# Will this change to a Trainium2 kernel pass its check?

The kernel runs 3 model parts in a row (w2v, aftf, olmo1) on the 8 cores of one Trainium2 chip. It is written with Tile and Bass and kept as a source tree under src/, which a build step joins into one file. The check builds it, runs it in the instruction-level simulator with the race detector on, and compares the outputs with a reference. The source before the change passes.

## The change

~~~diff
--- a/src/common/mlp.py
+++ b/src/common/mlp.py
@@ -44,16 +44,16 @@
             s.last(e, out, a.pair[3])
             banks.give(e.tick(copy(out[:, r0 : r0 + nr, T * (j % 4) : T * (j % 4) + T], ps.rearrange("p (s t) -> p s t", t=T))))
             yield
-def run(K, p, ups=(), downs=(), beside=None, loads=()):
+def run(K, p, ups=(), downs=(), beside=None, loads=(), each=1):
     a = K.A
     with section(K, f"mlp_{p.hid}_{len(ups)}{len(downs)}") as s:
         banks = Banks(K, s)
         if beside:
             beside.into(s, (4,))
-        for other, steps in ((None, up(K, s, p, banks, ups)), (beside, down(K, s, p, banks, downs))):
+        for steps in (up(K, s, p, banks, ups), down(K, s, p, banks, downs)):
             for _ in steps:
                 if banks.i == 1:
                     K.stream.put(K, s, loads, (s.pe, 1))
-                if other:
-                    other.step()
+                for _ in range(each if beside else 0):
+                    beside.step()
 
--- a/src/olmo1/enter.py
+++ b/src/olmo1/enter.py
@@ -1,6 +1,5 @@
 from src.common import norms
 from src.common.section import section
-from src.common.types import ALU
 from src.olmo1.config import EPS
 def run(K, y):
     nc, a = K.nc, K.A
@@ -13,7 +12,7 @@
         s.last(s.pool, a["power"])
 def columns(K):
     nc, a = K.nc, K.A
-    z, z3, vec = a["zg2"], a["z3_s"], a["vec3"]
+    z, z3 = a["zg2"], a["z3_s"]
     x = z[0:32, :].rearrange("p (f k) -> p f k", k=8)
     with section(K, "columns_olmo1") as s:
         for half, clock in enumerate((s.dve, s.act)):
@@ -21,13 +20,9 @@
             for k in range(4):
                 step = nc.tensor.transpose(ps[:, 32 * k : 32 * k + 32], x[:, :, 4 * half + k], a["ident"][0:32, 0:32])
             clock.wait(s.pe.tick(step))
-            for k in range(8):
-                c, src = 8 * (k // 4) + 4 * half + k % 4, ps[:, 32 * (k % 4) : 32 * (k % 4) + 32]
-                if half:
-                    step = nc.scalar.mul(z3[:, c, :], src, vec[:, c : c + 1])
-                else:
-                    step = nc.vector.tensor_scalar(out=z3[:, c, :], in0=src, scalar1=vec[:, c : c + 1], scalar2=None, op0=ALU.mult)
-            s.free(clock.tick(step), z3, a.pair[2], vec)
+            copy = (nc.vector.tensor_copy, nc.scalar.copy)[half]
+            step = copy(z3[:, 4 * half : 4 * half + 4, :], ps[:, 0:128].rearrange("p (k t) -> p k t", k=4))
+            s.free(clock.tick(step), z3, a.pair[2])
         for h in range(2):
             step = nc.vector.tensor_copy(a["y2c"][:, 4 * h : 4 * h + 4, :].rearrange("p s n -> p (s n)"), a["y2"][0:32, :])
         s.dve.tick(step)
--- /dev/null
+++ b/src/olmo1/fold.py
@@ -0,0 +1,22 @@
+from src.common.types import ACTF, ALU
+class Fold:
+    def __init__(self, K, c):
+        self.K, self.c, self.i, self.added = K, c, 0, []
+        self.todo = [(w, k) for w in ("up", "gate") for k in range(8)]
+    def into(self, s, _):
+        self.s, self.added = s, []
+    def step(self):
+        if self.i == len(self.todo):
+            return
+        (w, k), a, s = self.todo[self.i], self.K.A, self.s
+        low, high, g, t = a[f"{w}{self.c}0"], a[f"{w}{self.c}1"], a["vec3"], a[f"ft{self.c}{self.i % 2}"]
+        nc = self.K.nc
+        s.act.wait(*self.added[-2:-1])
+        done = s.act.tick(nc.scalar.activation(out=t[:, :], in_=high[:, k, :], func=ACTF.Copy, scale=g[:, 8 + k : 9 + k]))
+        s.dve.wait(done)
+        step = nc.vector.scalar_tensor_tensor(out=low[:, k, :], in0=low[:, k, :], scalar=g[:, k : k + 1], in1=t[:, :], op0=ALU.mult, op1=ALU.add)
+        self.added.append(s.dve.tick(step))
+        s.last(s.act, high, g, t)
+        s.last(s.dve, low, g, t)
+        self.i += 1
+
--- a/src/olmo1/gateup.py
+++ b/src/olmo1/gateup.py
@@ -8,11 +8,11 @@
         for j in range(2):
             ps, sg = a.pair[(2 * q + j) % 4], a[f"sg{j}"]
             for i, w in enumerate(("gate", "up")):
-                for c in range(16):
-                    piece = a[f"{w}{half}{c // 8}"]
-                    lhsT = piece[:, c % 8, :].rearrange("p (m j) -> p m j", j=4)[:, :, 2 * (q % 2) + j]
+                for c in range(8):
+                    piece = a[f"{w}{half}0"]
+                    lhsT = piece[:, c, :].rearrange("p (m j) -> p m j", j=4)[:, :, 2 * (q % 2) + j]
                     s.last(s.pe, piece)
-                    step = nc.tensor.matmul(ps[:, i, 0:256], lhsT=lhsT, rhs=z[:, :, 32 * c : 32 * c + 32], start=c == 0, stop=c == 15)
+                    step = nc.tensor.matmul(ps[:, i, 0:256], lhsT=lhsT, rhs=z[:, :, 32 * c : 32 * c + 32], start=c == 0, stop=c == 7)
                 full = s.pe.tick(step)
                 if s.pe.n == 1:
                     K.stream.put(K, s, loads, full)
--- a/src/olmo1/plan.py
+++ b/src/olmo1/plan.py
@@ -2,18 +2,20 @@
 KB = 1024
 AT = {"gate00": 0, "gate01": 8, "up00": 46, "up01": 54, "gate10": 86, "gate11": 94, "up10": 16, "up11": 114}
 SINCE = {"gate10": 10, "gate11": 12, "up10": 11, "up11": 13}
-DOWN = {"dn00": (70, 13), "dn01": (78, 13), "dn10": (26, 15), "dn11": (165, 16)}
+DOWN = {"dn00": (70, 13), "dn01": (78, 13), "dn10": (26, 15), "dn11": (156, 16)}
 PLAN = {
     **{n: (o * KB, (128, 8, 512), BF16, SINCE.get(n, 2), 15 if o < 16 else 16) for n, o in AT.items()},
     **{n: (o * KB, (128, 4, 4, 256), BF16, since, 17) for n, (o, since) in DOWN.items()},
-    "z3_s": (67 * KB, (128, 16, 32), BF16, 15, 16),
-    "z3_d": (135 * KB, (128, 8, 512), BF16, 11, 16),
+    **{f"ft0{i}": ((16 + 2 * i) * KB, (128, 512), F32, 6, 6) for i in range(2)},
+    **{f"ft1{i}": ((62 + 2 * i) * KB, (128, 512), F32, 12, 15) for i in range(2)},
+    "z3_s": (67 * KB, (128, 8, 32), BF16, 15, 16),
+    "z3_d": (135 * KB, (128, 8, 256), BF16, 11, 16),
     "sel": (44 * KB, (32, 224), BF16, 14, 17),
     "sel_f": (45 * KB, (32, 224), F32, 14, 14),
     "y2c": (102 * KB, (32, 8, 256), BF16, 15, 16),
     "res3": (122 * KB, (32, 8, 256), BF16, 15, 17),
     **{f"hid3_s{q}": ((62 + q) * KB, (128, 2, 256), BF16, 16, 17) for q in range(4)},
-    **{f"hid3_d{q}": ((127, 156, 0, 8)[q] * KB, (128, 8, 512), BF16, 16, 17) for q in range(4)},
+    **{f"hid3_d{q}": ((127, 165, 0, 8)[q] * KB, (128, 8, 512), BF16, 16, 17) for q in range(4)},
     "sg0": (193 * KB, (128, 256), F32, 16, 16),
     "sg1": (194 * KB, (128, 256), F32, 16, 16),
     **{f"y3_{i}": (66 * KB + 512 * i, (128, 256), BF16, 17, 17) for i in range(2)},
--- a/src/schedule.py
+++ b/src/schedule.py
@@ -6,6 +6,7 @@
 from src.common.context import Kernel
 from src.olmo1 import down, gateup
 from src.olmo1 import enter as olmo1_enter
+from src.olmo1 import fold as olmo1_fold
 from src.olmo1 import load as olmo1_load
 from src.olmo1 import plan as olmo1_plan
 from src.w2v import attend, load, qkv
@@ -46,22 +47,24 @@
         both = attend.Attend(K, (w2v.A, w2v.B))
         attend.steps(K, both, 12)
         scatter(K, "mixA_d", "mixA_s")
+        olmo1_load.cast(K)
         attend.steps(K, both, 4)
         project.matmuls(K, A)
         project.norm(K, A)
         project.columns(K, A)
         gather(K, "hA_d", "hA_s")
+        load_(K, "olmo1_0", olmo1_load.gate_up(K, "gate00", "gate01", "up00", "up01"))
         attend.steps(K, both, 4)
-        mlp.run(K, A, range(4), loads=olmo1_load.gate_up(K, "gate00", "gate01", "up00", "up01"))
-        mlp.run(K, A, downs=range(4))
+        fold = olmo1_fold.Fold(K, 0)
+        mlp.run(K, A, range(4), beside=fold, each=2)
+        mlp.run(K, A, downs=range(4), beside=fold)
         scatter(K, "pA_d0", "pA_s0")
-        mlp.run(K, A, downs=range(4, 8))
+        mlp.run(K, A, downs=range(4, 8), beside=fold)
         pA = scatter(K, "pA_d1", "pA_s1", later=True)
         attend.steps(K, both, 5)
         pA()
         scatter(K, "mixB_d", "mixB_s")
         aftf_load.cast(K)
-        olmo1_load.cast(K)
     with exchange.round_of(K, 6, "x1_d", "hB_d", "mix2_d", "h2_d0", "h2_d1", "y0_root"):
         finish.run(K, A, ("stg2", 0))
         enter.run(K, a["yA"])
@@ -75,39 +78,41 @@
         warm.run(K, 40)
         mix.run(K, aftf_load.late(K))
         scatter(K, "mix2_d", "mix2_s")
-        mlp.run(K, B, range(3))
+        mlp.run(K, B, (0, 1), loads=olmo1_load.gate_up(K, "up10"))
         project.matmuls(K, P)
         project.norm(K, P)
-        mlp.run(K, B, (3,))
+        mlp.run(K, B, (2,))
         for p in (C, D):
             project.columns(K, p)
             gather(K, p.hd, p.h)
         stores.send_stripes(K, a["y0_root"], w2v.A.stripes, a["yA"])
-        mlp.run(K, B, downs=(0, 1, 2, 3))
-    with exchange.round_of(K, 3, "p2_0_d0", "p2_0_d1", "z3_d"):
-        mlp.run(K, C, range(4), range(4), loads=olmo1_load.gate_up(K, "gate10", "up10", "up11") + olmo1_load.down(K, "dn00", "dn01"))
+        mlp.run(K, B, (3,), (0, 1))
+    with exchange.round_of(K, 5, "p2_0_d0", "p2_0_d1", "z3_d", "pB_d0", "pB_d1"):
+        mlp.run(K, C, range(4), range(4), loads=olmo1_load.gate_up(K, "gate10", "up11"))
         scatter(K, "p2_0_d0", "p2_0_s0")
         mlp.run(K, C, downs=range(4, 8))
         scatter(K, "p2_0_d1", "p2_0_s1")
-        mlp.run(K, D, range(4))
+        mlp.run(K, B, downs=(2, 3, 4))
         finish.run(K, C, ("stg2", 2))
         olmo1_enter.run(K, a["y2"])
-        mlp.run(K, B, downs=(4, 5))
+        mlp.run(K, B, downs=(5, 6))
         olmo1_enter.columns(K)
         z3 = gather(K, "z3_d", "z3_s", later=True)
-        mlp.run(K, B, downs=(6, 7))
-        mlp.run(K, D, downs=range(8))
+        mlp.run(K, B, downs=(7,))
+        fold = olmo1_fold.Fold(K, 1)
+        mlp.run(K, D, range(4), beside=fold, loads=olmo1_load.gate_up(K, "gate11"))
         z3()
-        load_(K, "olmo1_late", olmo1_load.gate_up(K, "gate11") + olmo1_load.down(K, "dn10"))
-    with exchange.round_of(K, 7, "hid3_d0", "hid3_d1", "pB_d0", "pB_d1", "p2_1_d0", "p2_1_d1", "res3"):
-        gateup.quarter(K, 0)
-        gather(K, "hid3_d0", "hid3_s0")
         scatter(K, "pB_d0", "pB_s0")
         scatter(K, "pB_d1", "pB_s1")
-        gateup.quarter(K, 1, olmo1_load.down(K, "dn11"))
+    with exchange.round_of(K, 5, "hid3_d0", "hid3_d1", "p2_1_d0", "p2_1_d1", "res3"):
+        gateup.quarter(K, 0, olmo1_load.down(K, "dn00", "dn01"))
+        gather(K, "hid3_d0", "hid3_s0")
+        gateup.quarter(K, 1)
         gather(K, "hid3_d1", "hid3_s1")
+        mlp.run(K, D, downs=range(8), beside=fold, each=2)
         scatter(K, "p2_1_d0", "p2_1_s0")
         scatter(K, "p2_1_d1", "p2_1_s1")
+        load_(K, "olmo1_late", olmo1_load.down(K, "dn10", "dn11"))
         scatter(K, "res3", "y2c")
         down.selector(K)
     with exchange.round_of(K, 6, "hid3_d2", "hid3_d3", "y0_root", "y1_root", "y2_root0", "y2_root1"):
~~~

## Review

The change folds vec3 into OLMo1 weights, moves tiles in src/olmo1/plan.py and shifts steps and sends within and between the rounds of src/schedule.py. What do the first round in src/schedule.py and the second as far as line 80 contain before the change?

~~~text
$ cat -n src/schedule.py | sed -n '1,80p'
1	from src.aftf import enter, mix, near
2	from src.aftf import groups as aftf_groups
3	from src.aftf import load as aftf_load
4	from src.aftf import plan as aftf_plan
5	from src.common import arena, consts, exchange, finish, mlp, project, stores, warm
6	from src.common.context import Kernel
7	from src.olmo1 import down, gateup
8	from src.olmo1 import enter as olmo1_enter
9	from src.olmo1 import load as olmo1_load
10	from src.olmo1 import plan as olmo1_plan
11	from src.w2v import attend, load, qkv
12	from src.w2v import enter as w2v_enter
13	from src.w2v import config as w2v
14	from src.w2v import plan as w2v_plan
15	from src.w2v.groups import GROUP
16	PLAN = {**consts.PLAN, **w2v_plan.PLAN, **aftf_plan.PLAN, **olmo1_plan.PLAN}
17	def run(tc, ins, outs):
18	    nc = tc.nc
19	    with nc.sbuf_tensor("arena", [128, arena.SIZE // 4], arena.F32) as slab:
20	        K = Kernel(tc, ins, outs, arena.Arena(nc, slab, PLAN))
21	        with tc.manual_schedule():
22	            stages(K)
23	def stages(K):
24	    a, load_ = K.A, K.stream.issue
25	    A, B, (C, D), P = GROUP["A"], GROUP["B"], aftf_groups.STRIPES, aftf_groups.PROJECT
26	    load_(K, "first", load.first(K))
27	    K.read_rank()
28	    load.norm_vectors(K)
29	    consts.make(K)
30	    load_(K, "heads", load.entered(K) + load.heads(K) + aftf_load.positions(K) + load.kept(K))
31	    load.other_vectors(K)
32	    with exchange.round_of(K, 6, "h0_1", "mixA_d", "mixB_d", "hA_d", "pA_d0", "pA_d1"):
33	        load.cast(K, 0, 16)
34	        w2v_enter.run(K)
35	        gather(K, "h0_1", "h0_s")
36	        load.biases(K)
37	        load.cast(K, 16, 39)
38	        near.weigh(K)
39	        qkv.run(K, 0)
40	        near.flip(K)
41	        load.residual(K)
42	        qkv.run(K, 1, load.second(K) + aftf_load.early(K))
43	        aftf_load.vectors(K)
44	        olmo1_load.vectors(K)
45	        aftf_load.biases(K)
46	        both = attend.Attend(K, (w2v.A, w2v.B))
47	        attend.steps(K, both, 12)
48	        scatter(K, "mixA_d", "mixA_s")
49	        attend.steps(K, both, 4)
50	        project.matmuls(K, A)
51	        project.norm(K, A)
52	        project.columns(K, A)
53	        gather(K, "hA_d", "hA_s")
54	        attend.steps(K, both, 4)
55	        mlp.run(K, A, range(4), loads=olmo1_load.gate_up(K, "gate00", "gate01", "up00", "up01"))
56	        mlp.run(K, A, downs=range(4))
57	        scatter(K, "pA_d0", "pA_s0")
58	        mlp.run(K, A, downs=range(4, 8))
59	        pA = scatter(K, "pA_d1", "pA_s1", later=True)
60	        attend.steps(K, both, 5)
61	        pA()
62	        scatter(K, "mixB_d", "mixB_s")
63	        aftf_load.cast(K)
64	        olmo1_load.cast(K)
65	    with exchange.round_of(K, 6, "x1_d", "hB_d", "mix2_d", "h2_d0", "h2_d1", "y0_root"):
66	        finish.run(K, A, ("stg2", 0))
67	        enter.run(K, a["yA"])
68	        project.matmuls(K, B)
69	        project.columns(K, aftf_groups.ENTER)
70	        x1 = gather(K, "x1_d", "x1_s", later=True)
71	        project.norm(K, B)
72	        project.columns(K, B)
73	        x1()
74	        gather(K, "hB_d", "hB_s")
75	        warm.run(K, 40)
76	        mix.run(K, aftf_load.late(K))
77	        scatter(K, "mix2_d", "mix2_s")
78	        mlp.run(K, B, range(3))
79	        project.matmuls(K, P)
80	        project.norm(K, P)
~~~

schedule.py line 20 builds the arena from the joined plan. How does the arena place a tile by offset, and what does it assert of tiles that share the same bytes?

~~~text
$ cat -n src/common/arena.py | sed -n '1,28p'
1	from src.common.types import BF16, F32
2	SIZE = 207 * 1024
3	PAIRS = 4
4	def width(shape, dtype):
5	    n = 4 if dtype == F32 else 2
6	    for d in shape[1:]:
7	        n *= d
8	    return n
9	def check(plan):
10	    rows = [(o, o + width(s, t), a, b, n) for n, (o, s, t, a, b) in plan.items()]
11	    for i, (lo, hi, a, b, n) in enumerate(rows):
12	        assert hi <= SIZE and lo % 32 == 0, f"{n} ends at {hi}"
13	        for lo2, hi2, a2, b2, n2 in rows[:i]:
14	            assert hi <= lo2 or hi2 <= lo or b < a2 or b2 < a, f"{n} and {n2} share bytes in stages {max(a, a2)}..{min(b, b2)}"
15	class Arena:
16	    def __init__(self, nc, slab, plan):
17	        check(plan)
18	        base = nc.lookup_mloc(slab).addr
19	        self.t = {n: nc.alloc_sbuf_tensor_at(n, list(s), t, offset=base + o) for n, (o, s, t, _, _) in plan.items()}
20	        for name, shape in (("y0_root", [1280, 1024]), ("y1_root", [512, 1024]), ("y2_root0", [128, 2048]), ("y2_root1", [128, 2048])):
21	            self.t[name] = nc.dram_tensor(name, shape, BF16)
22	        self.pair = [nc.alloc_psum_tensor(f"pair{i}", [128, 2, 512], F32) for i in range(PAIRS)]
23	    def __getitem__(self, name):
24	        return self.t[name]
25	    def bank(self, i):
26	        return self.pair[i // 2][:, i % 2, :]
27	    def half(self, i):
28	        return self.pair[i // 2][:, i % 2, :].bitcast(BF16)
~~~

What do section, s.last, s.free, tick and wait in src/common/section.py do, and which semaphores do they use?

~~~text
$ cat -n src/common/section.py | sed -n '1,40p'
1	from contextlib import contextmanager
2	ENGINES = ("tensor", "scalar", "vector", "gpsimd")
3	def whole(t):
4	    return t[tuple(slice(None) for _ in t.shape)]
5	class Clock:
6	    def __init__(self, section, engine, sem):
7	        self.section, self.engine, self.sem, self.n, self.seen = section, engine, sem, 0, {}
8	    def tick(self, step):
9	        step.then_inc(self.sem, 1)
10	        self.n += 1
11	        return self, self.n
12	    def wait(self, *marks):
13	        for clock, n in marks:
14	            if clock.section is self.section and self.seen.get(clock, 0) < n:
15	                self.seen[clock] = n
16	                self.engine.wait_ge(clock.sem, n)
17	class Section:
18	    def __init__(self, nc, sems, done):
19	        self.done, self.at_end, self.loads = done, {}, {}
20	        self.sp = Clock(self, nc.sync, None)
21	        self.clocks = [Clock(self, getattr(nc, e), sem) for e, sem in zip(ENGINES, sems)]
22	        self.pe, self.act, self.dve, self.pool = self.clocks
23	    def free(self, mark, *tensors):
24	        self.done.setdefault((mark[0].sem, mark[1]), []).extend(map(whole, tensors))
25	    def last(self, clock, *tensors):
26	        for t in tensors:
27	            self.at_end[clock, t.name] = t
28	    def close(self):
29	        for (clock, _), t in self.at_end.items():
30	            self.free((clock, clock.n), t)
31	        for c in self.clocks:
32	            if c.n:
33	                self.done.setdefault((c.sem, c.n), [])
34	@contextmanager
35	def section(K, name):
36	    done = {}
37	    with K.nc.named_scope(name), K.tc.tile_critical(name=name, done=done):
38	        s = Section(K.nc, K.sems, done)
39	        yield s
40	        s.close()
~~~

schedule.py gave the first round and the second as far as line 80; arena.py line 14 asserts that no two tiles share bytes in overlapping stage ranges; section.py line 16 waits on shared per-engine semaphores, and free and last release tiles. What do the round, gather and scatter functions in exchange.py do?

~~~text
$ cat -n src/common/exchange.py | sed -n '1,40p'
1	from contextlib import contextmanager
2	from concourse import mybir
3	from concourse.replica_groups import get_cc_xor_peer_info
4	from src.common.section import whole
5	from src.common.types import CORES, GROUPS
6	@contextmanager
7	def round_of(K, transfers, *filled):
8	    outs = [whole(K.A[n]) for n in filled]
9	    with K.tc.collective(replica_groups=GROUPS, shared_outs=outs, sems=transfers) as cc:
10	        K.round = (cc, iter(cc.sems))
11	        yield
12	        assert next(K.round[1], None) is None, "the round has transfers left"
13	def send(K, dst, src, later, **how):
14	    cc, sems = K.round
15	    arrived = next(sems)
16	    with K.nc.named_scope("send_" + src.tensor.name):
17	        inc = cc.remote_dma_broadcast_einops(dst, src, remote_sem=arrived, **how)
18	        if later:
19	            return lambda: cc.wait_inc(arrived, inc, acquire=[dst], block_collective=True)
20	        cc.wait_inc(arrived, inc, acquire=[dst])
21	def gather(K, dst, src, later=False):
22	    flat = src if len(src.shape) == 2 else src.rearrange("p k t -> p (k t)")
23	    return send(K, dst, flat, later, repeat="R p c -> S p R c")
24	def scatter(K, dst, src, later=False):
25	    return send(K, dst, src, later, rearrange="R p S c -> S p R c")
26	def to_root(K, dst, parts):
27	    cc, sems = K.round
28	    arrived = next(sems)
29	    for place, src in parts(0):
30	        K.nc.gpsimd.dma_start(out=place, in_=src)
31	    for arm in K.tc.SwitchCoreId([mybir.EngineType.Pool], n=128):
32	        rank = arm.logical % CORES
33	        if rank:
34	            peer = get_cc_xor_peer_info(arm.logical, rank)
35	            for place, src in parts(rank):
36	                cc.remote_dma(place, src, remote_sem=arrived, pid=peer.peer_pid, routing_id=peer.peer_routing_id, dma_engine_mask=peer.peer_dma_mask)
37	        else:
38	            masks = [get_cc_xor_peer_info(arm.logical + r, r).peer_dma_mask for r in range(1, CORES)]
39	            cc.wait_entry_barrier(synchronizes=[whole(dst)])
40	            cc.wait_inc(arrived, len(parts(0)) * sum(m.bit_count() for m in masks), acquire=[whole(dst)])
~~~

section.py gave the clocks. How do up, down and run in mlp.py issue, which banks do they use, and how does beside.step interleave with them?

~~~text
$ cat -n src/common/mlp.py | sed -n '1,58p'
1	from src.common.section import section
2	from src.common.types import ACTF
3	def chunks(T):
4	    n = 8 if 8 * T <= 512 else 4
5	    return [(r, n) for r in range(0, 8, n)]
6	class Banks:
7	    def __init__(self, K, s):
8	        self.K, self.s, self.i, self.emptied = K, s, 0, []
9	    def take(self, n):
10	        self.s.pe.wait(*self.emptied[-2:-1] if self.i > 1 else ())
11	        self.i += 1
12	        return self.K.A.bank(6 + (self.i - 1) % 2)[:, 0:n]
13	    def give(self, mark):
14	        self.emptied.append(mark)
15	        return mark
16	def up(K, s, p, banks, tiles):
17	    nc, a, T = K.nc, K.A, p.T
18	    h, w, hid = a[p.hd], a[p.wup], a[p.hid]
19	    for j in tiles:
20	        for r0, nr in chunks(T):
21	            ps = banks.take(nr * T)
22	            for k in range(8):
23	                cols = h[:, r0 : r0 + nr, T * k : T * k + T]
24	                mm = nc.tensor.matmul(ps, lhsT=w[:, k, 128 * j : 128 * j + 128], rhs=cols, start=k == 0, stop=k == 7)
25	            s.act.wait(s.pe.tick(mm))
26	            b, out = a[p.vec][:, p.bup + j : p.bup + j + 1], hid[:, j, r0 * T : r0 * T + nr * T]
27	            s.last(s.pe, h, w)
28	            s.last(s.act, hid, a[p.vec], a.pair[3])
29	            banks.give(s.act.tick(nc.scalar.activation(out=out, in_=ps, func=ACTF.Gelu_apprx_tanh, bias=b)))
30	            yield
31	def down(K, s, p, banks, tiles):
32	    nc, a, T = K.nc, K.A, p.T
33	    w, hid = a[p.wdn], a[p.hid]
34	    s.pe.wait(*banks.emptied[-1:])
35	    for j in tiles:
36	        for r0, nr in chunks(T):
37	            ps = banks.take(nr * T)
38	            for k in range(4):
39	                mm = nc.tensor.matmul(ps, lhsT=w[:, k, 128 * j : 128 * j + 128], rhs=hid[:, k, r0 * T : r0 * T + nr * T], start=k == 0, stop=k == 3)
40	            e, copy = ((s.dve, nc.vector.tensor_copy), (s.act, nc.scalar.copy))[banks.i % 2]
41	            e.wait(s.pe.tick(mm))
42	            out = a[f"{p.ps}{j // 4}"]
43	            s.last(s.pe, w, hid)
44	            s.last(e, out, a.pair[3])
45	            banks.give(e.tick(copy(out[:, r0 : r0 + nr, T * (j % 4) : T * (j % 4) + T], ps.rearrange("p (s t) -> p s t", t=T))))
46	            yield
47	def run(K, p, ups=(), downs=(), beside=None, loads=()):
48	    a = K.A
49	    with section(K, f"mlp_{p.hid}_{len(ups)}{len(downs)}") as s:
50	        banks = Banks(K, s)
51	        if beside:
52	            beside.into(s, (4,))
53	        for other, steps in ((None, up(K, s, p, banks, ups)), (beside, down(K, s, p, banks, downs))):
54	            for _ in steps:
55	                if banks.i == 1:
56	                    K.stream.put(K, s, loads, (s.pe, 1))
57	                if other:
58	                    other.step()
~~~

The diff moves the offsets of dn11 and hid3_d1 in src/olmo1/plan.py and adds the ft tiles. What do the unchanged lines of that file, including vec3, hold?

~~~text
$ cat -n src/olmo1/plan.py | sed -n '1,22p'
1	from src.common.types import BF16, F32
2	KB = 1024
3	AT = {"gate00": 0, "gate01": 8, "up00": 46, "up01": 54, "gate10": 86, "gate11": 94, "up10": 16, "up11": 114}
4	SINCE = {"gate10": 10, "gate11": 12, "up10": 11, "up11": 13}
5	DOWN = {"dn00": (70, 13), "dn01": (78, 13), "dn10": (26, 15), "dn11": (165, 16)}
6	PLAN = {
7	    **{n: (o * KB, (128, 8, 512), BF16, SINCE.get(n, 2), 15 if o < 16 else 16) for n, o in AT.items()},
8	    **{n: (o * KB, (128, 4, 4, 256), BF16, since, 17) for n, (o, since) in DOWN.items()},
9	    "z3_s": (67 * KB, (128, 16, 32), BF16, 15, 16),
10	    "z3_d": (135 * KB, (128, 8, 512), BF16, 11, 16),
11	    "sel": (44 * KB, (32, 224), BF16, 14, 17),
12	    "sel_f": (45 * KB, (32, 224), F32, 14, 14),
13	    "y2c": (102 * KB, (32, 8, 256), BF16, 15, 16),
14	    "res3": (122 * KB, (32, 8, 256), BF16, 15, 17),
15	    **{f"hid3_s{q}": ((62 + q) * KB, (128, 2, 256), BF16, 16, 17) for q in range(4)},
16	    **{f"hid3_d{q}": ((127, 156, 0, 8)[q] * KB, (128, 8, 512), BF16, 16, 17) for q in range(4)},
17	    "sg0": (193 * KB, (128, 256), F32, 16, 16),
18	    "sg1": (194 * KB, (128, 256), F32, 16, 16),
19	    **{f"y3_{i}": (66 * KB + 512 * i, (128, 256), BF16, 17, 17) for i in range(2)},
20	    "vec3": (197 * KB + 320, (128, 16), F32, 0, 15),
21	    "vec3_b": (197 * KB + 384, (128, 16), BF16, 0, 5),
22	}
~~~

The arena check at arena.py line 14 covers the whole joined plan. Which offsets and stage ranges does src/aftf/plan.py give to tiles near the moved bytes?

~~~text
$ cat -n src/aftf/plan.py | sed -n '1,37p'
1	from src.common.types import BF16, F32
2	KB = 1024
3	PLAN = {
4	    "pos": (42 * KB, (128, 4, 512), BF16, 0, 9),
5	    "nearT": (156 * KB + 256, (128, 1280), BF16, 0, 10),
6	    "wq2": (22 * KB, (128, 8, 128), BF16, 0, 10),
7	    "wk2": (24 * KB, (128, 8, 128), BF16, 0, 10),
8	    "wv2": (20 * KB, (128, 8, 128), BF16, 0, 10),
9	    "wup2": (26 * KB, (128, 8, 512), BF16, 0, 14),
10	    "wdn2": (34 * KB, (128, 4, 1024), BF16, 0, 14),
11	    "wo2": (70 * KB, (128, 8, 1024), BF16, 8, 12),
12	    "x1_s": (123 * KB + 512, (128, 8, 64), BF16, 8, 10),
13	    "x1_d": (135 * KB, (128, 8, 512), BF16, 7, 10),
14	    "heT": (62 * KB, (128, 512), BF16, 10, 10),
15	    "hvT": (63 * KB, (128, 512), BF16, 10, 10),
16	    "sig": (64 * KB, (128, 512), BF16, 10, 10),
17	    "heN": (65 * KB, (128, 4, 128), BF16, 10, 10),
18	    "hvN": (66 * KB, (128, 4, 128), BF16, 10, 10),
19	    "rden": (114 * KB, (128, 512), F32, 10, 10),
20	    "mix2_s": (119 * KB, (128, 8, 64), BF16, 10, 12),
21	    "mix2_d": (120 * KB, (128, 8, 64), BF16, 10, 12),
22	    "xC": (110 * KB, (64, 1024), F32, 8, 15),
23	    "zg2": (205 * KB, (64, 1024), BF16, 8, 15),
24	    **{f"h2_s{h}": (124 * KB + 512 + 512 * h, (128, 8, 32), BF16, 12, 14) for h in range(2)},
25	    **{f"h2_d{h}": ((127 + 4 * h) * KB, (128, 8, 256), BF16, 10, 14) for h in range(2)},
26	    **{f"hid2_{h}": ((155 + 2 * h) * KB, (128, 4, 256), BF16, 14, 14) for h in range(2)},
27	    **{f"p2_{h}_s{j}": ((165 + 8 * h + 2 * j) * KB, (128, 8, 128), BF16, 14, 15) for h in range(2) for j in range(2)},
28	    **{f"p2_{h}_d{j}": ((169 + 8 * h + 2 * j) * KB, (128, 8, 128), BF16, 10, 15) for h in range(2) for j in range(2)},
29	    "y2": (42 * KB, (64, 1024), BF16, 15, 17),
30	    "bo2": (199 * KB, (64, 1024), BF16, 5, 8),
31	    "bd2": (201 * KB, (64, 1024), BF16, 5, 15),
32	    "vec2": (197 * KB + 160, (128, 40), F32, 0, 15),
33	    "vec2_b": (198 * KB, (128, 40), BF16, 0, 7),
34	    "stg2": (197 * KB + 512, (128, 3, 16), F32, 4, 15),
35	    "negmax": (198 * KB + 512, (128, 8), F32, 0, 10),
36	    "bkrow": (198 * KB + 128, (1, 128), BF16, 0, 10),
37	}
~~~

The plans showed hid3_s0 to hid3_s3 at 62 to 65 KB, under ft10 and ft11. Hazards: fold writing over sends in flight, tiles moved to 156 and 165 KB, rounds with five transfers, ACT and DVE waits, the Copy call. Where does lib define critical sections, rounds and waits?

~~~text
$ grep -rnE 'def (tile_critical|collective|wait_inc|wait_entry_barrier|remote_dma_broadcast_einops|remote_dma|manual_schedule|alloc_semaphore|activation|mul|alloc_sbuf_tensor_at|scalar_tensor_tensor)\b' lib/concourse
(library or docs, not printed)
~~~

Which pages in docs describe critical sections, their done map, overlap of addresses between tensors and the release of a source that a remote transfer reads?

~~~text
$ grep -rnE 'tile_critical|overlap|shared_outs|block_collective|wait_inc|alloc_sbuf_tensor_at' docs
(library or docs, not printed)
~~~

exchange.py line 17 sends without local_sem. What do the lines of tile.py ahead of wait_inc say of the sender's later writes into a source?

~~~text
$ cat -n lib/concourse/tile.py | sed -n '640,718p'
(library or docs, not printed)
~~~

The lookup for critical sections pointed to 02-tile.md lines 118 to 160, under docs/trainium-docs. How are aliases ordered at section edges, and how are counts of one semaphore in two sections kept apart?

~~~text
$ cat -n docs/trainium-docs/programming-models/02-tile.md | sed -n '116,170p'
(library or docs, not printed)
~~~

02-tile.md showed that, with done=, tensors which alloc_sbuf_tensor_at put on common bytes under differing names count as aliases (unless the kernel builds its own SBTensorHandle for one), that Tile orders accesses to aliases except between instructions of one and the same body, and that the waits of a body on a semaphore listed in done= are offset by its count at the section's entry. What do lines 586 to 642 of tile.py say of a send without local_sem and of a later write to its source?

~~~text
$ cat -n lib/concourse/tile.py | sed -n '586,642p'
(library or docs, not printed)
~~~

tile.py lines 632 to 638 showed that a send without local_sem gets a Tile completion semaphore; that a later writer of its source waits for the read is likely, but inferred. Copy with a tensor scale and rounding remain open and are weighed as small. Does the changed kernel pass the check?

## Verdict

1. The change folds vec3 into the low OLMo1 weights, halves z3_d, and moves dn11, hid3_d1, pB and D's down step.
2. Weightiest: Fold(1) writes ft10 (62 to 64 KB) over hid3_s0 and hid3_s1 while their gathers may still read; the plan's end at stage 15 hides this. Before, hid3_s bytes held no such tile. exchange.py 17 gives no local_sem, so the send has a completion semaphore of Tile (tile.py 632-638) and Tile likely tracks the source read; by 02-tile.md 154, with done=, Tile takes tensors put on common bytes by alloc_sbuf_tensor_at under differing names (with no SBTensorHandle of the kernel's own) as aliases and orders accesses to them except between instructions of one and the same body: likely closed.
3. hid2_1 (157 to 159) now outlives quarter 1; hid3_d1 moved to 165 (p2_0, ended at finish C), and dn11 at 156 loads after D's down step: closed.
4. Fold 0 does 8+4+4=16 steps; Fold 1 has 4+16 slots for 16, and its first four touch up10 and up11, not gate11: closed.
5. Fold's ACT and DVE waits point backward in program order; ft reuse waits on added[-2]. Rounds use 5 and 5 transfers. For semaphores listed in done=, a body's waits are offset by the count at entry (02-tile.md line 157). The z3 wait precedes pB sends that no z3 arrival needs: closed.
6. Open: BF16 rounding, and Copy with a tensor scale; both likely harmless.

Forecast: passes.

## The check

~~~text
tile_stack_w2v_aftf_olmo1.py: 37 modules, 1196 lines
Relative error of output 0 in the simulator: 3.564e-03
Relative error of output 1 in the simulator: 4.761e-03
Relative error of output 2 in the simulator: 5.763e-03
1 passed
~~~

## What the pass rests on

The run passed on all three outputs, with output 2 at 5.763e-03. Safety likely rests most on hid3_d1 at 165 KB, because hid2_1 at 157 to 159 KB must survive until D's down step. If hid3_d1 and dn11 trade places again, what does the check report?

The place of hid3_d1 at 165 KB guards hid2_1, which D's up step writes before the gather of hid3_d1 and D's down step now reads after it. With the former places, hid3_d1 covers 156 to 164 KB and so all of hid2_1. The stage numbers still satisfy arena.py line 14. Once the arrivals have landed, PE reads bytes that were last written through hid3_d1, so hid2_1 is lost and the read check should report it.

~~~diff
--- a/src/olmo1/plan.py
+++ b/src/olmo1/plan.py
@@ -2,7 +2,7 @@
 KB = 1024
 AT = {"gate00": 0, "gate01": 8, "up00": 46, "up01": 54, "gate10": 86, "gate11": 94, "up10": 16, "up11": 114}
 SINCE = {"gate10": 10, "gate11": 12, "up10": 11, "up11": 13}
-DOWN = {"dn00": (70, 13), "dn01": (78, 13), "dn10": (26, 15), "dn11": (156, 16)}
+DOWN = {"dn00": (70, 13), "dn01": (78, 13), "dn10": (26, 15), "dn11": (165, 16)}
 PLAN = {
     **{n: (o * KB, (128, 8, 512), BF16, SINCE.get(n, 2), 15 if o < 16 else 16) for n, o in AT.items()},
     **{n: (o * KB, (128, 4, 4, 256), BF16, since, 17) for n, (o, since) in DOWN.items()},
@@ -15,7 +15,7 @@
     "y2c": (102 * KB, (32, 8, 256), BF16, 15, 16),
     "res3": (122 * KB, (32, 8, 256), BF16, 15, 17),
     **{f"hid3_s{q}": ((62 + q) * KB, (128, 2, 256), BF16, 16, 17) for q in range(4)},
-    **{f"hid3_d{q}": ((127, 165, 0, 8)[q] * KB, (128, 8, 512), BF16, 16, 17) for q in range(4)},
+    **{f"hid3_d{q}": ((127, 156, 0, 8)[q] * KB, (128, 8, 512), BF16, 16, 17) for q in range(4)},
     "sg0": (193 * KB, (128, 256), F32, 16, 16),
     "sg1": (194 * KB, (128, 256), F32, 16, 16),
     **{f"y3_{i}": (66 * KB + 512 * i, (128, 256), BF16, 17, 17) for i in range(2)},
~~~

Likely a bad read: the build should succeed, and the simulator should stop at a matmul of D's down step in src/common/mlp.py, likely with "potentially conflicting with", because hid2_1 then holds bytes of hid3_d1.

~~~text
tile_stack_w2v_aftf_olmo1.py: 37 modules, 1196 lines
E   concourse.bass_interp.WorkerFailure: Worker process crashed during simulation: 2 (exit code 1), 4 (exit code 1), 5 (exit code 1)
E   Worker 2 raised RuntimeError: Attempt to read data for sbuf tensor timed_kernel/hid2_1_184 (id: 97) accessed memory that's potentially conflicting with
E     - timed_kernel/hid3_d1_228 (debug: Some(OpDebugInfo(OpDebugInfoData { op_name: None, tensorizer_id: None, filename: Some("tile_stack_w2v_aftf_olmo1.py"), lineno: Some(396), bass_funcname: Some("common_arena__Arena.__init__"), kernel_name: Some("test_tile_stack_w2v_aftf_olmo1:timed_kernel"), 
E    [len(self.mem_ids) = 149]
E   caused by RuntimeError: in instruction I-2768: OpDebugInfo(OpDebugInfoData { op_name: None, tensorizer_id: None, filename: Some("tile_stack_w2v_aftf_olmo1.py"), lineno: Some(525), bass_funcname: Some("common_mlp__down"), kernel_name: Some("test_tile_stack_w2v_aftf_olmo1:timed_kernel/mlp_hid2_1_08"), 
E   (The other workers' errors are in this exception's `raised`, and on stderr.)
1 failed
~~~

## Why

In the changed src/schedule.py, D's up step fills hid2_1 at 157 to 159 KB, the next round gathers hid3_d1, and D's down step then reads hid2_1. With hid3_d1 at 165 KB in src/olmo1/plan.py the check passed. With hid3_d1 back at 156 KB and dn11 at 165 KB, the build went through, and worker 2 stopped in common_mlp__down of mlp_hid2_1_08: its read of hid2_1 was refused as potentially conflicting with hid3_d1. The runs do not isolate the order of ft10 against the gathers from hid3_s0 and hid3_s1. In these versions reads of hid2_1 held where they all preceded the round that gathers hid3_d1, or where hid3_d1 lay on other bytes, and failed where neither was so, although the stage ranges in the plan did not clash.

Read before the verdict: src/schedule.py:1-80, src/common/arena.py:1-28, src/common/section.py:1-40, src/common/exchange.py:1-40, src/common/mlp.py:1-58, src/olmo1/plan.py:1-22, src/aftf/plan.py:1-37, lib/concourse/tile.py:640-718, docs/trainium-docs/programming-models/02-tile.md:116-170, lib/concourse/tile.py:586-642.
